# Will this change to a Trainium2 kernel pass its check?

The kernel runs 3 model parts in a row (gemma, jetmoe, whisper) on the 8 cores of one Trainium2 chip. It is written with Tile and Bass and kept as a source tree under src/, which a build step joins into one file. The check builds it, runs it in the instruction-level simulator with the race detector on, and compares the outputs with a reference. The source before the change passes.

## The change

~~~diff
--- a/src/common/plan.py
+++ b/src/common/plan.py
@@ -114,6 +114,7 @@
         "shared_turned": 6,
         "shared_rows": (6, 7),
         "gathered": (1, 2, 3, 4, 5, 7),
+        "dense": (1, 2, 3, 6),
         "cut": ({"vector": 0, "scalar": 1}, {"vector": 2, "scalar": 3}, {"vector": 4}, {"scalar": 5}),
         "turned": ((6, 7), (6, 7), (6, 7), (6, 7)),
         "sums": ({"vector": 0, "scalar": 1}, {"vector": 2, "scalar": 3}, {"vector": 2}, {"scalar": 3}),
--- a/src/jetmoe/overflow.py
+++ b/src/jetmoe/overflow.py
@@ -28,12 +28,14 @@
 def overflow_flag(k):
     place = k.route_ps[0:1, 80:81]
     product(k.nc, place, k.over[:], k.groups[0:N, N_CORES:N])
-    k.nc.vector.tensor_scalar(k.flag[:], place, 1.0, None, ALU.min)
+    k.nc.vector.tensor_scalar(k.flag[:], place, 1.0, None, ALU.max)
 def load_flag(k):
     (k.overflows,) = load_values(k, k.flag[0:1, 0:1], [PE, DVE, ACT, POOL, SP], 0, 1, "counts are not negative")
 CHUNK = 256
 FETCH_PAD = 44
 HALF = NF // 2
+def dense_bank(k, n):
+    return k.bank[k.map.banks("dense")[n]]
 def dense_scales(k, scratch):
     nc, tile = k.nc, k.map.tile
     mine = tile("dense_w", "dense_mine", [P, TB, E], F32)
@@ -44,8 +46,8 @@
     wide = tile("dense_w", "dense_rstd", [P, T], F32)
     for b in range(TB):
         diagonal(k, scratch, k.rstd[:, b : b + 1])
-        sum_rows(k, k.bank[0][:, ts(b, P)], scratch)
-    copy(nc, DVE, wide[:], k.bank[0][:])
+        sum_rows(k, dense_bank(k, 0)[:, ts(b, P)], scratch)
+    copy(nc, DVE, wide[:], dense_bank(k, 0)[:])
     return weight, wide
 def dense_hidden(k, wide, hid):
     nc, tile = k.nc, k.map.tile
@@ -56,9 +58,9 @@
             for n, name in enumerate(("w_gate", "w_up")):
                 src = k.ins[name][:, :, :].rearrange("o (p j) f -> p (o j) f", p=P)
                 nc.gpsimd.dma_start(out=w[n][:], in_=src[:, :, bass.ds(f * P + half * HALF * P, P)])
-                accumulate(nc, k.bank[n][:], [(w[n][:, j, :], k.xT[:, j, :]) for j in range(ND)])
-            out = units[:, bass.ds(f, 1), :].rearrange("p o t -> p (o t)")
-            gated(nc, AF.Silu, out, k.bank[0][:], k.bank[1][:], wide[:], (act[:], act[:], up[:]))
+                accumulate(nc, dense_bank(k, n)[:], [(w[n][:, j, :], k.xT[:, j, :]) for j in range(ND)])
+            out, products = units[:, bass.ds(f, 1), :].rearrange("p o t -> p (o t)"), [dense_bank(k, n)[:] for n in (0, 1)]
+            gated(nc, AF.Silu, out, *products, wide[:], (act[:], act[:], up[:]))
 def dense_down(k, weight, hid, part):
     nc, tile = k.nc, k.map.tile
     w = tile("dense_w", "dense_down", [P, NF, CHUNK])
@@ -69,7 +71,7 @@
         src = k.ins["w_down"][:, :, :].rearrange("o (fb p) d -> p (o fb) d", p=P)
         nc.gpsimd.dma_start(out=w[:], in_=src[:, :, cols])
         for b in range(TB):
-            ps = k.bank[2 + b % 2][:, 0:CHUNK]
+            ps = dense_bank(k, 2 + b % 2)[:, 0:CHUNK]
             accumulate(nc, ps, [(hid[f // HALF][:, f % HALF, ts(b, P)], w[:, f, :]) for f in range(NF)])
             nc.vector.tensor_scalar(rows[b % 2][:], ps, weight[:, b : b + 1], None, ALU.mult)
             nc.gpsimd.dma_start(out=place[b, :, cols], in_=rows[b % 2][:])
@@ -90,5 +92,5 @@
     nc.vector.tensor_tensor(sx, sx, own[OWN:P, :], ALU.add)
     nc.vector.memset(k.weigh[:], 0.0)
     m.free("dense_w", "dense_a", "dense_b")
-    k.warm(FETCH_PAD, 0)
+    k.warm(FETCH_PAD, k.map.banks("dense")[0])
 
~~~

## Review

The change alters the flag from ALU.min to ALU.max in overflow_flag and moves the dense path to banks 1, 2, 3, 6. How do lines 1 to 80 of src/jetmoe/overflow.py read before the change?

~~~text
$ cat -n src/jetmoe/overflow.py | sed -n '1,80p'
1	import concourse.bass as bass
2	from src.common.matmul import accumulate, copy, product
3	from src.common.registers import load_values
4	from src.common.spread import diagonal, sum_rows
5	from src.common.steps import gated
6	from src.common.types import ACT, AF, ALU, AX, BF16, DVE, F32, I32, N_CORES, P, PE, POOL, SP, ts
7	from src.jetmoe.config import CAP, D, E, ND, NF, OWN, T, TB, WIN
8	N = N_CORES + 1
9	def overflow_limits(k):
10	    pool = k.nc.gpsimd
11	    pool.tensor_tensor(k.groups[:, 0:N_CORES], k.before[:, 1:N], k.before[:, 0:N_CORES], ALU.subtract)
12	    pool.memset(k.groups[:, N_CORES:N], 1.0)
13	    part = k.map.tile("route", "limit_i", [N, 1], I32)
14	    pool.iota(part[:], pattern=[[1, 1]], base=0, channel_multiplier=1)
15	    pool.tensor_scalar(k.limit[:], part[:], float(N_CORES), float(CAP - WIN), ALU.is_equal, ALU.mult)
16	    pool.tensor_scalar(k.limit[:], k.limit[:], float(WIN), None, ALU.add)
17	def overflow_product(k):
18	    held = k.route_ps[0:N, 64 : 64 + E]
19	    product(k.nc, held, k.groups[:], k.total[:])
20	    return held
21	def overflow_counts(k, held):
22	    nc, tile = k.nc, k.map.tile
23	    over = tile("route", "over", [N, E + 1], F32)
24	    nc.vector.tensor_scalar(over[:, 0:E], held, k.limit[:], None, ALU.is_gt)
25	    nc.vector.tensor_reduce(over[:, E : E + 1], over[:, 0:E], AX, ALU.add)
26	    k.over = tile("route", "over16", [N, 1], BF16)
27	    nc.vector.tensor_copy(k.over[:], over[:, E : E + 1])
28	def overflow_flag(k):
29	    place = k.route_ps[0:1, 80:81]
30	    product(k.nc, place, k.over[:], k.groups[0:N, N_CORES:N])
31	    k.nc.vector.tensor_scalar(k.flag[:], place, 1.0, None, ALU.min)
32	def load_flag(k):
33	    (k.overflows,) = load_values(k, k.flag[0:1, 0:1], [PE, DVE, ACT, POOL, SP], 0, 1, "counts are not negative")
34	CHUNK = 256
35	FETCH_PAD = 44
36	HALF = NF // 2
37	def dense_scales(k, scratch):
38	    nc, tile = k.nc, k.map.tile
39	    mine = tile("dense_w", "dense_mine", [P, TB, E], F32)
40	    sel = k.is_mine[:].rearrange("p (b e) -> p b e", b=1)
41	    nc.vector.tensor_tensor(mine[:], k.gates[:], sel.to_broadcast([P, TB, E]), ALU.mult)
42	    weight = tile("temp", "dense_weight", [P, TB], F32)
43	    nc.vector.tensor_reduce(weight[:], mine[:], AX, ALU.add)
44	    wide = tile("dense_w", "dense_rstd", [P, T], F32)
45	    for b in range(TB):
46	        diagonal(k, scratch, k.rstd[:, b : b + 1])
47	        sum_rows(k, k.bank[0][:, ts(b, P)], scratch)
48	    copy(nc, DVE, wide[:], k.bank[0][:])
49	    return weight, wide
50	def dense_hidden(k, wide, hid):
51	    nc, tile = k.nc, k.map.tile
52	    w = [tile("dense_w", f"dense_{name}", [P, ND, P]) for name in ("gate", "up")]
53	    act, up = (tile("dense_w", name, [P, T], F32) for name in ("dense_act", "dense_mult"))
54	    for half, units in enumerate(hid):
55	        with k.tc.For_i(0, HALF, name=f"dense_hidden{half}") as f:
56	            for n, name in enumerate(("w_gate", "w_up")):
57	                src = k.ins[name][:, :, :].rearrange("o (p j) f -> p (o j) f", p=P)
58	                nc.gpsimd.dma_start(out=w[n][:], in_=src[:, :, bass.ds(f * P + half * HALF * P, P)])
59	                accumulate(nc, k.bank[n][:], [(w[n][:, j, :], k.xT[:, j, :]) for j in range(ND)])
60	            out = units[:, bass.ds(f, 1), :].rearrange("p o t -> p (o t)")
61	            gated(nc, AF.Silu, out, k.bank[0][:], k.bank[1][:], wide[:], (act[:], act[:], up[:]))
62	def dense_down(k, weight, hid, part):
63	    nc, tile = k.nc, k.map.tile
64	    w = tile("dense_w", "dense_down", [P, NF, CHUNK])
65	    rows = [tile("dense_w", f"dense_rows{n}", [P, CHUNK], F32) for n in range(2)]
66	    place = part[:, :].rearrange("(q b) d -> b q d", b=TB)
67	    with k.tc.For_i(0, D // CHUNK, name="dense_down") as c:
68	        cols = bass.ds(c * CHUNK, CHUNK)
69	        src = k.ins["w_down"][:, :, :].rearrange("o (fb p) d -> p (o fb) d", p=P)
70	        nc.gpsimd.dma_start(out=w[:], in_=src[:, :, cols])
71	        for b in range(TB):
72	            ps = k.bank[2 + b % 2][:, 0:CHUNK]
73	            accumulate(nc, ps, [(hid[f // HALF][:, f % HALF, ts(b, P)], w[:, f, :]) for f in range(NF)])
74	            nc.vector.tensor_scalar(rows[b % 2][:], ps, weight[:, b : b + 1], None, ALU.mult)
75	            nc.gpsimd.dma_start(out=place[b, :, cols], in_=rows[b % 2][:])
76	def dense(k):
77	    nc, m = k.nc, k.map
78	    part = nc.dram_tensor("dense_part", [T, D], F32)
79	    mine = nc.dram_tensor("dense_mine_rows", [OWN, D], F32)
80	    hid = [m.tile(region, region, [P, HALF, T], BF16) for region in ("dense_a", "dense_b")]
~~~

Where in src are the banks named, planned and handed out?

~~~text
$ grep -rnE bank src
src/jetmoe/dispatch.py:16:def half_bank(k):
src/jetmoe/dispatch.py:17:    return k.bank[k.map.banks("x_turned")][:].bitcast(BF16).rearrange("p (j t) -> p j t", j=ND // 2)
src/jetmoe/dispatch.py:20:    turn(k.nc, k.const.ident, [(half_bank(k)[:, j, :], xv[:, 8 * h + j, :]) for j in range(ND // 2)])
src/jetmoe/dispatch.py:24:        moves = [(k.xT[:, j, ts(b, P)], half_bank(k)[:, j - js.start, :], j) for j in range(js.start, js.stop)]
src/jetmoe/dispatch.py:28:    k.nc.vector.tensor_tensor(k.xT[:, js, ts(b, P)], half_bank(k), scale, ALU.mult)
src/jetmoe/dispatch.py:30:    return SUMS.one([k.bank[b] for b in k.map.banks("gathered")], j)
src/jetmoe/dispatch.py:45:    out = k.bank[k.map.banks("gathered")[-1]][:, 2 * STRIDE : 2 * STRIDE + CAP]
src/jetmoe/down.py:16:        k, SUMS.one(k.bank[b:], slot), w, k.hid[:, fb, :],
src/jetmoe/down.py:24:def see_hidden(k, p, banks):
src/jetmoe/down.py:25:    if banks > p.seen:
src/jetmoe/down.py:26:        k.nc.tensor.wait_ge(p.upped, banks)
src/jetmoe/down.py:27:        p.seen = banks
src/jetmoe/down.py:47:    sums = SUMS.of_bank(k.bank[b], n)
src/jetmoe/down.py:62:        tb = k.bank[b][:].bitcast(BF16)
src/jetmoe/down.py:69:    src, dst = k.bank[TURN_BANKS[g][u]][:].bitcast(BF16)[:, 0:width], k.y_send[i][:, u, at : at + width]
src/jetmoe/down.py:77:    b = k.bank
src/jetmoe/down.py:100:    b = k.bank
src/jetmoe/overflow.py:47:        sum_rows(k, k.bank[0][:, ts(b, P)], scratch)
src/jetmoe/overflow.py:48:    copy(nc, DVE, wide[:], k.bank[0][:])
src/jetmoe/overflow.py:59:                accumulate(nc, k.bank[n][:], [(w[n][:, j, :], k.xT[:, j, :]) for j in range(ND)])
src/jetmoe/overflow.py:61:            gated(nc, AF.Silu, out, k.bank[0][:], k.bank[1][:], wide[:], (act[:], act[:], up[:]))
src/jetmoe/overflow.py:72:            ps = k.bank[2 + b % 2][:, 0:CHUNK]
src/jetmoe/route.py:41:    k.route_ps = k.map.bank("route", [P, 512])
src/jetmoe/shared.py:5:def shared_bank(k):
src/jetmoe/shared.py:6:    return k.bank[k.map.banks("shared")]
src/jetmoe/shared.py:8:    out = shared_bank(k)[:, 0 : 2 * FSL].rearrange("p (n f) -> p n f", n=2)
src/jetmoe/shared.py:11:    nc, bank = k.nc, shared_bank(k)
src/jetmoe/shared.py:16:        return nc.scalar.activation(sg[:], bank[:, 0:FSL], AF.Silu, scale=rs)
src/jetmoe/shared.py:18:        out, up = hs[:].rearrange("p (j i) -> p j i", j=FSJ), by_block(bank[:, FSL : 2 * FSL])
src/jetmoe/shared.py:27:    return k.bank[k.map.banks("shared_turned")][:].bitcast(BF16)[:, 0 : 2 * P]
src/jetmoe/shared.py:45:    banks = k.map.banks("shared_rows")
src/jetmoe/shared.py:46:    return k.bank[banks[b % len(banks)]][:, 0:DSL]
src/jetmoe/order.py:27:    k.warm = Warm(k, make_zeros(k, "zeros"), lambda bank: k.bank[bank])
src/jetmoe/plan.py:46:    k.bank = [None, *(m.bank("all", [P, 512], turn=i) for i in range(1, N_BANKS))]
src/jetmoe/plan.py:47:def place_last_bank(k):
src/jetmoe/plan.py:48:    k.bank[0] = k.map.bank("all", [P, 512])
src/jetmoe/routed.py:37:                k, SUMS.one(k.bank, f), w, k.hT[:, j, :],
src/jetmoe/routed.py:48:    groups = [[f for b in banks for f in range(PER_BANK * b, min(PER_BANK * b + PER_BANK, NF))] for banks in FIRST_ROWS]
src/jetmoe/routed.py:55:def gate_banks():
src/jetmoe/routed.py:59:    for b, fs in gate_banks():
(140 lines in all)
~~~

The bank grep shows order.py, which sets up the warm. In what order do the steps of order.py run around the dense branch?

~~~text
$ cat -n src/jetmoe/order.py | sed -n '18,97p'
18	)
19	from src.jetmoe.routed import Pipeline, gate_section, up_section
20	from src.jetmoe.shared import shared_activate, shared_gather, shared_products, shared_rows_exchange, shared_turn
21	FETCHING = (PE, DVE, ACT, POOL, SP)
22	def first_part(k):
23	    place_early(k)
24	    load_shared(k)
25	    load_own_gates(k)
26	    k.nc.scalar.preload_act_table(AF.Silu)
27	    k.warm = Warm(k, make_zeros(k, "zeros"), lambda bank: k.bank[bank])
28	    make_tables(k)
29	    overflow_limits(k)
30	    count_routed(k)
31	def second_part(k):
32	    number_slots(k)
33	    pick_mine(k)
34	    owner_totals(k)
35	    owned_mask(k)
36	def third_part(k):
37	    owned_products(k)
38	    first, held = window_product(k), overflow_product(k)
39	    window_starts(k, first)
40	    overflow_counts(k, held)
41	    owned_positions(k)
42	    weigh_rows(k)
43	def fourth_part(k):
44	    overflow_flag(k)
45	    weigh_turn(k)
46	    load_window_starts(k)
47	def begin_start(k):
48	    k.map.free("route")
49	    place_start(k)
50	    k.squares, k.hs = [], []
51	def turn_half(k, b, h):
52	    transpose_tile(k, b, h)
53	    evacuate_tile(k, b, h)
54	def gather(k, b):
55	    sum_squares(k, b)
56	    gather_tile(k, b)
57	def shared_tile(k, b):
58	    shared_products(k, b)
59	    norm_scale(k, b)
60	    k.hs.append(shared_activate(k, b))
61	def load_counts(k):
62	    load_slots_in_use(k)
63	    load_flag(k)
64	def last_tiles(k):
65	    last = TB - 1
66	    k.tc.mark_branch_hint_location("dense", "LikelyTaken", engines=FETCHING)
67	    gather(k, last)
68	    turn_half(k, last, 0)
69	    norm_scale(k, last)
70	    shared_tile(k, last - 1)
71	    slot_scales_prepare(k)
72	    turn_half(k, last, 1)
73	    slot_scales(k)
74	    evacuate_gathered(k, (ND - 1, *range(0, 4)))
75	    shared_products(k, last)
76	    evacuate_gathered(k, range(4, BLOCKS_BEFORE))
77	    for b in range(last):
78	        shared_turn(k, b, k.hs[b])
79	    keep_own_rows(k)
80	def fall_back(k):
81	    with k.tc.If(k.overflows > 0, label="dense"):
82	        dense(k)
83	def gate_projection(k, *hand_over):
84	    place_experts(k)
85	    k.p = Pipeline(k)
86	    open_exchange(k, *hand_over)
87	    gate_section(k, k.p)
88	def up_projection(k):
89	    arrivals = shared_gather(k)
90	    place_routed(k)
91	    up_section(k, k.p)
92	    for arrival in arrivals:
93	        arrival.wait()
94	    place_send(k)
95	def rows(k):
96	    down_section(k, k.p)
97	    k.map.free("sg", "hs_all")
~~~

The flag at overflow.py line 31 becomes at least 1.0 under ALU.max, and load_values at line 33 is given 0 and 1 as limits. Where is load_values defined, and which other callers in src give it limits?

~~~text
$ grep -rnE 'load_values|min_val|max_val|value_load|s_assert|values_load' src
src/jetmoe/overflow.py:3:from src.common.registers import load_values
src/jetmoe/overflow.py:33:    (k.overflows,) = load_values(k, k.flag[0:1, 0:1], [PE, DVE, ACT, POOL, SP], 0, 1, "counts are not negative")
src/jetmoe/route.py:3:from src.common.registers import load_values
src/jetmoe/route.py:69:    k.start_of = [0, *load_values(k, k.starts[0:1, 1:E], [DVE, ACT], 0, CAP - WIN, CLAMPED)]
src/jetmoe/route.py:71:    (k.n_slots,) = load_values(k, k.starts[0:1, E : E + 1], [PE], 16, CAP, CLAMPED)
src/common/registers.py:2:def load_values(k, src, engines, low, high, reason):
src/common/registers.py:3:    _, values = k.nc.values_load_multi_w_load_instructions(
src/common/registers.py:4:        src, engines=engines, min_val=low, max_val=high, skip_runtime_bounds_check_because=reason
src/common/registers.py:22:        name: nc.snap(reg, engines=[engine], donate=True, min_val=0, max_val=largest[name])
~~~

The diff adds the dense entry after gathered in common/plan.py. What does the bank map hold near line 117?

~~~text
$ cat -n src/common/plan.py | sed -n '80,150p'
80	PLAN = {"all": _ALL, "gemma": _GEMMA, "jetmoe": _JETMOE, "whisper": _WHISPER}
81	BANKS = {
82	    "gemma": {
83	        "xT": (0, 1, 6),
84	        "k": 2,
85	        "v": 3,
86	        "q": (4, 5),
87	        "rot": 7,
88	        "scores": 6,
89	        "pT": 1,
90	        "mix": 7,
91	        "g_a2": 0,
92	        "g_m2": 2,
93	        "y": (2, 3),
94	        "row_y": 1,
95	        "row_x": 7,
96	        "row_z": 0,
97	        "sum_y": 0,
98	        "sum_x": 6,
99	        "sum_z": 0,
100	        "x1T": 0,
101	        "r2": 6,
102	        "w_gate": (4, 2),
103	        "w_up": (5, 3),
104	        "w_gate_section": (0, 2, 4),
105	        "w_up_section": (1, 3, 5),
106	        "y2": (6, 7),
107	    },
108	    "jetmoe": {
109	        "route": 5,
110	        "weigh": 4,
111	        "all": tuple(range(N_BANKS)),
112	        "x_turned": 6,
113	        "shared": 0,
114	        "shared_turned": 6,
115	        "shared_rows": (6, 7),
116	        "gathered": (1, 2, 3, 4, 5, 7),
117	        "cut": ({"vector": 0, "scalar": 1}, {"vector": 2, "scalar": 3}, {"vector": 4}, {"scalar": 5}),
118	        "turned": ((6, 7), (6, 7), (6, 7), (6, 7)),
119	        "sums": ({"vector": 0, "scalar": 1}, {"vector": 2, "scalar": 3}, {"vector": 2}, {"scalar": 3}),
120	    },
121	    "whisper": {
122	        "ln_rows": 5,
123	        "b_qkv": 4,
124	        "hT": (7, 5),
125	        "x_own": 4,
126	        "qk": 6,
127	        "v": 7,
128	        "qkT": 5,
129	        "qkcT": 7,
130	        "self_scores": (6, 5, 7),
131	        "self_pT": 6,
132	        "self_mix": 5,
133	        "memT": (0, 1),
134	        "kv": (2, 3, 4),
135	        "kv_last": (6, 7),
136	        "columns": (5, 6),
137	        "gram": 7,
138	        "cq_rows": 0,
139	        "cq_gb": 5,
140	        "cq": 7,
141	        "cqT": 7,
142	        "cqcT": 5,
143	        "cross_scores": (0, 3),
144	        "cross_pT": (0, 1, 3, 4),
145	        "norm": 0,
146	        "cross_mix": (2, 5),
147	        "upgb": 4,
148	        "x2T": 7,
149	        "up": (0, 1, 2, 3, 4),
150	        "spread3": 6,
~~~

order.py line 81 is inside fall_back. Who calls fall_back, last_tiles, load_counts, place_last_bank and the other parts, and in which order?

~~~text
$ grep -rnE 'fall_back|last_tiles|load_counts|place_last_bank|gate_projection|keep_own_rows|fourth_part|begin_start|shared_rows_exchange|turn_half|shared_turned|def bank|def banks' src
src/jetmoe/shared.py:27:    return k.bank[k.map.banks("shared_turned")][:].bitcast(BF16)[:, 0 : 2 * P]
src/jetmoe/shared.py:59:def shared_rows_exchange(k):
src/jetmoe/order.py:12:from src.jetmoe.loads import keep_own_rows, load_own_gates, load_shared
src/jetmoe/order.py:20:from src.jetmoe.shared import shared_activate, shared_gather, shared_products, shared_rows_exchange, shared_turn
src/jetmoe/order.py:43:def fourth_part(k):
src/jetmoe/order.py:47:def begin_start(k):
src/jetmoe/order.py:51:def turn_half(k, b, h):
src/jetmoe/order.py:61:def load_counts(k):
src/jetmoe/order.py:64:def last_tiles(k):
src/jetmoe/order.py:68:    turn_half(k, last, 0)
src/jetmoe/order.py:72:    turn_half(k, last, 1)
src/jetmoe/order.py:79:    keep_own_rows(k)
src/jetmoe/order.py:80:def fall_back(k):
src/jetmoe/order.py:83:def gate_projection(k, *hand_over):
src/jetmoe/order.py:98:    shared_rows_exchange(k)
src/jetmoe/plan.py:47:def place_last_bank(k):
src/jetmoe/routed.py:46:def gate_projection(k, p):
src/jetmoe/routed.py:76:        gate_projection(k, p)
src/jetmoe/loads.py:19:def keep_own_rows(k):
src/whisper/cross_kv.py:64:    def bank(shape):
src/schedule.py:12:    begin_start, collect_first, end, fall_back, first_part, fourth_part, gate_projection, gather, last_rows, last_sums,
src/schedule.py:13:    last_tiles, load_counts, rows, second_part, shared_tile, third_part, turn_half, up_projection,
src/schedule.py:15:from src.jetmoe.plan import add_slots, place_gates, place_last_bank, place_ring
src/schedule.py:48:    down_tile(g, 3, lambda: fourth_part(j))
src/schedule.py:49:    begin_start(j)
src/schedule.py:50:    turn_half(j, 0, 0)
src/schedule.py:54:    turn_half(j, 0, 1)
src/schedule.py:56:    turn_half(j, 1, 0)
src/schedule.py:58:    load_counts(j)
src/schedule.py:59:    place_last_bank(j)
src/schedule.py:60:    turn_half(j, 1, 1)
src/schedule.py:63:    turn_half(j, 2, 0)
src/schedule.py:65:    turn_half(j, 2, 1)
src/schedule.py:73:    last_tiles(j)
src/schedule.py:76:    fall_back(j)
src/schedule.py:79:    gate_projection(j, w.x_landing)
src/common/arena.py:33:    def bank(self, layer, bank, shape, dtype, name):
src/common/arena.py:47:    def banks(self, what):
src/common/arena.py:49:    def bank(self, what, shape, dtype=F32, turn=0):
src/common/plan.py:114:        "shared_turned": 6,
~~~

Dispatch reads bank 6 and the gathered banks per the grep. Which engines write and read these banks in dispatch.py?

~~~text
$ cat -n src/jetmoe/dispatch.py | sed -n '1,75p'
1	from src.common.matmul import accumulate, copy, evacuate_scaled, turn
2	from src.common.norms import rsqrt, square_sum
3	from src.common.order import ignore
4	from src.common.spread import split
5	from src.common.types import ACT, ALU, BF16, DVE, P, ts
6	from src.jetmoe.config import CAP, D, EPS, ND, PER_BANK, STRIDE, SUMS, TB
7	def sum_squares(k, b):
8	    junk = k.hT[:].rearrange("p j s -> p (j s)")[:, 0:D]
9	    k.squares.append(square_sum(k.nc, k.x[b], k.ssq[:, b : b + 1], junk))
10	def norm_scale(k, b):
11	    sums, one = k.ssq[:, b : b + 1], k.rstd[:, b : b + 1]
12	    k.nc.vector.tensor_scalar(sums, sums, 1.0 / D, EPS, ALU.mult, ALU.add)
13	    rsqrt(k, one, sums)
14	def x_blocks(k, b):
15	    return k.x[b].rearrange("p (q j) -> p j q", j=ND)
16	def half_bank(k):
17	    return k.bank[k.map.banks("x_turned")][:].bitcast(BF16).rearrange("p (j t) -> p j t", j=ND // 2)
18	def transpose_tile(k, b, h):
19	    xv = x_blocks(k, b)
20	    turn(k.nc, k.const.ident, [(half_bank(k)[:, j, :], xv[:, 8 * h + j, :]) for j in range(ND // 2)])
21	def evacuate_tile(k, b, h):
22	    js = ts(h, ND // 2)
23	    if b == TB - 1 and h == 1:
24	        moves = [(k.xT[:, j, ts(b, P)], half_bank(k)[:, j - js.start, :], j) for j in range(js.start, js.stop)]
25	        evacuate_scaled(k.nc, ACT, moves, k.gT)
26	        return
27	    scale = k.gT[:, js].rearrange("p (j t) -> p j t", t=1).to_broadcast([P, ND // 2, P])
28	    k.nc.vector.tensor_tensor(k.xT[:, js, ts(b, P)], half_bank(k), scale, ALU.mult)
29	def gather_place(k, j):
30	    return SUMS.one([k.bank[b] for b in k.map.banks("gathered")], j)
31	def gather_tile(k, b):
32	    for j in range(ND):
33	        k.nc.tensor.matmul(
34	            gather_place(k, j), x_blocks(k, b)[:, j, :], k.pick[:, b, :],
35	            start=b == 0 and j % PER_BANK == 0, stop=b == TB - 1, skip_group_check=True,
36	        )
37	def slot_scales_prepare(k):
38	    nc, tile = k.nc, k.map.tile
39	    parts = [tile("temp", name, [P, TB]) for name in ("rs_hi", "rs_lo")]
40	    split(nc, parts[0][:], parts[1][:], k.rstd[:])
41	    k.rs_wide = tile("keep", "rs_wide", [P, 2, TB, P])
42	    for n, part in enumerate(parts):
43	        copy(nc, DVE, k.rs_wide[:, n], part[:].rearrange("p (b o) -> p b o", o=1).to_broadcast([P, TB, P]))
44	def slot_scales(k):
45	    out = k.bank[k.map.banks("gathered")[-1]][:, 2 * STRIDE : 2 * STRIDE + CAP]
46	    accumulate(k.nc, out, [(k.rs_wide[:, n // TB, n % TB, :], k.pick[:, n % TB, :]) for n in range(2 * TB)])
47	    copy(k.nc, DVE, k.slot_rstd[:], out)
48	def evacuate_gathered(k, js, signal=None):
49	    for j in js:
50	        done = k.nc.vector.scalar_tensor_tensor(
51	            k.hT[:, j, :], gather_place(k, j), k.gT[:, j : j + 1], k.slot_rstd[:], ALU.mult, ALU.mult
52	        )
53	        if signal is not None:
54	            done.then_inc(signal, 1)
55	        else:
56	            ignore(k.tc, done, k.squares, "the slots' scales come from the squares already")
~~~

schedule.py line 76 places fall_back after last_tiles and before gate_projection. shared_products of the last tile writes bank 0 at order.py line 75. What does the schedule put between lines 44 and 90?

~~~text
$ cat -n src/schedule.py | sed -n '36,95p'
36	    j.x = in_place(g.out_all, D_JETMOE)
37	    j.pieces = weight_pieces(j.ins)
38	    place_ring(j)
39	    look_back(g.nc, [g.hid[NT - 1, NG - 1]])
40	    early_pieces(j, 3)
41	    down_tile(g, 0)
42	    first_part(j)
43	    early_pieces(j, EARLY)
44	    down_tile(g, 1)
45	    second_part(j)
46	    down_tile(g, 2)
47	    third_part(j)
48	    down_tile(g, 3, lambda: fourth_part(j))
49	    begin_start(j)
50	    turn_half(j, 0, 0)
51	    last_share(g)
52	    gather(j, 0)
53	    output_columns(g, 2)
54	    turn_half(j, 0, 1)
55	    gather(j, 1)
56	    turn_half(j, 1, 0)
57	    output_columns(g, 3)
58	    load_counts(j)
59	    place_last_bank(j)
60	    turn_half(j, 1, 1)
61	    shared_tile(j, 0)
62	    gather(j, 2)
63	    turn_half(j, 2, 0)
64	    shared_tile(j, 1)
65	    turn_half(j, 2, 1)
66	    end_gemma(g)
67	def jetmoe(g, j, w):
68	    store_gemma(g, range(NT - 1))
69	    look_back(g.nc, [g.out_all[NT - 1]])
70	    add_slots(j, RING)
71	    load_ring(j, EARLY, RING)
72	    store_gemma(g, [NT - 1])
73	    last_tiles(j)
74	    g.map.free("rows")
75	    j.map.free("hidden")
76	    fall_back(j)
77	    j.map.free("keep", "temp")
78	    place_x(w)
79	    gate_projection(j, w.x_landing)
80	    load_ring(j, RING, None)
81	    up_projection(j)
82	def jetmoe_to_whisper(j, w):
83	    def hand_on(k, i):
84	        cols = batch_columns(i)
85	        n = min(cols.stop, D_WHISPER) - cols.start
86	        if n > 0:
87	            to_everyone(k.ex, w.x_landing, slice(cols.start, cols.start + n), k.near[i][0:OWN:TB, 0, 0:n])
88	    rows(j)
89	    place_first(w)
90	    load_first(w)
91	    w.warm = Warm(w, j.warm.zeros)
92	    before_x(w)
93	    for i in range(LAST):
94	        sum_batch(j, i)
95	        hand_on(j, i)
~~~

Gathered sums are evacuated in part at order.py lines 74 and 76, and bank 0 holds the last tile's shared products. Which banks does the gate section still read after the dense branch?

~~~text
$ cat -n src/jetmoe/routed.py | sed -n '1,80p'
1	from src.common.ring import Blocks, Signals
2	from src.common.steps import critical, step
3	from src.common.types import AF, ALU, P
4	from src.jetmoe.config import (
5	    BLOCKS_BEFORE, BLOCKS_PER_PIECE, ND, NF, N_BANKS, N_GROUPS, N_PIECES, PER_BANK, SUMS, TB,
6	)
7	from src.jetmoe.dispatch import evacuate_gathered
8	from src.jetmoe.shared import shared_activate, shared_turn
9	class Pipeline:
10	    def __init__(self, k):
11	        for name in ("started", "tile3", "blocks", "gated", "upped", "filled", "summed", "sent"):
12	            setattr(self, name, k.sems.one(name))
13	        for name in ("full", "cut", "turned", "rows"):
14	            setattr(self, name, k.sems.many(name, N_GROUPS))
15	        self.freed = k.ring.freed
16	        self.seen = 0
17	        self.signal = Signals()
18	def slots_matmul(k, out, lhsT, rhs, first, **how):
19	    if first:
20	        return k.nc.tensor.matmul(out, lhsT, rhs, skip_group_check=True, **how)
21	    reg = k.shape_reg
22	    return k.nc.tensor.matmul(
23	        out.shape_from_register(reg), lhsT, rhs.shape_from_register(reg), skip_group_check=True, **how
24	    )
25	class Projection:
26	    def __init__(self, k, p, phase):
27	        self.k, self.p, self.phase = k, p, phase
28	        self.blocks = Blocks(k.ring, k.nc.tensor, phase * N_PIECES, N_PIECES, BLOCKS_PER_PIECE)
29	    def run(self, order, before=()):
30	        k, p, phase = self.k, self.p, self.phase
31	        before = dict(before)
32	        for j, f in order:
33	            w = self.blocks.at(j * NF + f, P)
34	            before.pop((j, f), lambda: None)()
35	            b, slot = divmod(f, PER_BANK)
36	            mm = slots_matmul(
37	                k, SUMS.one(k.bank, f), w, k.hT[:, j, :],
38	                first=j == 0, start=j == 0 and slot == 0, stop=j == ND - 1,
39	            )
40	            sems = [p.started] if (phase, j, f) == (1, 0, 0) else []
41	            if j == ND - 1 and (slot == PER_BANK - 1 or f == NF - 1):
42	                sems.append(p.filled)
43	            p.signal(mm, *sems, *self.blocks.used(j * NF + f))
44	        assert not before
45	FIRST_ROWS = ((1, 2, 3), (4, 5, 0), (6, 7))
46	def gate_projection(k, p):
47	    wait = k.nc.tensor.wait_ge
48	    groups = [[f for b in banks for f in range(PER_BANK * b, min(PER_BANK * b + PER_BANK, NF))] for banks in FIRST_ROWS]
49	    order = [(j, f) for group in groups for j in range(2) for f in group]
50	    order += [(j, f) for j in range(2, ND) for f in range(NF)]
51	    def finish_shared():
52	        shared_turn(k, TB - 1, k.hs_last, p)
53	        wait(p.blocks, ND - 1 - BLOCKS_BEFORE)
54	    Projection(k, p, 0).run(order, {(0, groups[1][0]): finish_shared, (0, groups[2][0]): lambda: wait(p.tile3, 4)})
55	def gate_banks():
56	    for b in range(N_BANKS):
57	        yield b, slice(PER_BANK * b, min(PER_BANK * (b + 1), NF))
58	def activate_gate(k, p):
59	    for b, fs in gate_banks():
60	        src, dst = SUMS.of_bank(k.bank[b], fs.stop - fs.start), k.sg[:, fs, :]
61	        step(k.nc.scalar, [(p.filled, b + 1)], lambda: k.nc.scalar.activation(dst, src, AF.Silu), p.gated)
62	def multiply_up(k, p):
63	    for b, fs in gate_banks():
64	        src, dst, sg = SUMS.of_bank(k.bank[b], fs.stop - fs.start), k.hid[:, fs, :], k.sg[:, fs, :]
65	        waits = [(p.filled, N_BANKS + b + 1)]
66	        step(k.nc.vector, waits, lambda: k.nc.vector.tensor_tensor(dst, src, sg, ALU.mult), p.upped)
67	def gate_section(k, p):
68	    nc = k.nc
69	    slots = k.ring.holding(0, N_PIECES)
70	    used = [k.hsT, k.hs_last, k.sg_last, k.rstd, k.const.ident, k.sg, k.hT, k.gT, k.slot_rstd, *k.bank]
71	    with critical(k, "gate", {(p.tile3, 4): used + slots}):
72	        k.shape_reg = nc.tensor.shape_register(0)
73	        nc.tensor.move_shape([k.shape_reg], [[(1, k.n_slots)]])
74	        shared_activate(k, TB - 1, p)
75	        evacuate_gathered(k, range(BLOCKS_BEFORE, ND - 1), signal=p.blocks)
76	        gate_projection(k, p)
77	        activate_gate(k, p)
78	def up_section(k, p):
79	    wait = k.nc.tensor.wait_ge
80	    freed_by_act = {(0, PER_BANK * b): lambda b=b: wait(p.gated, b + 1) for b in range(N_BANKS)}
~~~

The partial evacuation depends on constants not yet read. What are BLOCKS_BEFORE, ND, PER_BANK, SUMS, CAP, WIN and OWN in config.py?

~~~text
$ cat -n src/jetmoe/config.py | sed -n '1,60p'
1	from src.common.matmul import Accumulators
2	from src.common.plan import BANKS
3	from src.common.types import EIGHT, N_CORES, P
4	T = 512
5	TB = T // P
6	D = 2048
7	ND = D // P
8	E = 8
9	F = 2816
10	NF = F // P
11	FS = 1408
12	FSL = FS // N_CORES
13	FSA, FSB = P, FSL - P
14	FSJ = FSL // 16
15	DSL = D // N_CORES
16	OWN = T // N_CORES
17	QOWN = OWN // TB
18	EPS = 1e-5
19	CAP = 168
20	WIN = 32
21	STRIDE = 170
22	PER_BANK = 3
23	SUMS = Accumulators(PER_BANK, CAP, STRIDE)
24	N_BANKS = 8
25	UNIT = 2048
26	PIECE = 2 * UNIT
27	N_PIECES = ND * F // PIECE
28	BLOCKS_PER_PIECE = PIECE // P
29	RING = 11
30	EARLY = 5
31	BLOCKS_BEFORE = 11
32	GROUPS = ((0, 6), (6, 4), (10, 3), (13, 3))
33	N_GROUPS = len(GROUPS)
34	DOWN_BANKS = ((0, 3), (3, 3), (6, 2), (8, 2), (10, 3), (13, 3))
35	CUT_BANKS, TURN_BANKS, SUM_BANKS = (BANKS["jetmoe"][name] for name in ("cut", "turned", "sums"))
36	BATCHES = ((0,), (1,), (2, 3))
37	LAST = 2
38	IN_SBUF = (2, 4, 8)
39	DOWN = (
40	    [(r, 2, 0, 16) for r in range(0, 10, 2)]
41	    + [(r, 4, 0, 6) for r in range(10, 22, 4)]
42	    + [(r, 6, 6, 4) for r in range(10, 22, 6)]
43	    + [(r, 4, 10, 6) for r in range(10, 22, 4)]
44	)
45	COMPLETE = (7, 9, 12, 12)
46	SEND_BEHIND = 2 * N_PIECES + COMPLETE[1]
47	def input_shard_spec():
48	    return {
49	        "w_gate": (EIGHT, None, None),
50	        "w_up": (EIGHT, None, None),
51	        "w_down": (EIGHT, None, None),
52	        "w_sg": (None, EIGHT),
53	        "w_su": (None, EIGHT),
54	        "w_sd": (None, EIGHT),
55	    }
56	def batch_columns(i):
57	    first, (last, n) = GROUPS[BATCHES[i][0]][0], GROUPS[BATCHES[i][-1]]
58	    return slice(first * P, (last + n) * P)
59	def batch_width(i):
60	    return batch_columns(i).stop - batch_columns(i).start
~~~

Blocks 11 to 14 stay in gathered banks 4 and 5, and bank 0 keeps the last shared products until gate_section; banks 1, 2, 3, 6 carry none of these. Who uses weigh, sx and sum_to_owners?

~~~text
$ grep -rnE 'weigh|\bsx\b|sum_to_owners|def warm|class Warm|k\.warm|\.warm\(|def gated|def diagonal|def sum_rows|def load_flag|def value' src
src/jetmoe/overflow.py:32:def load_flag(k):
src/jetmoe/overflow.py:42:    weight = tile("temp", "dense_weight", [P, TB], F32)
src/jetmoe/overflow.py:43:    nc.vector.tensor_reduce(weight[:], mine[:], AX, ALU.add)
src/jetmoe/overflow.py:49:    return weight, wide
src/jetmoe/overflow.py:62:def dense_down(k, weight, hid, part):
src/jetmoe/overflow.py:74:            nc.vector.tensor_scalar(rows[b % 2][:], ps, weight[:, b : b + 1], None, ALU.mult)
src/jetmoe/overflow.py:81:    weight, wide = dense_scales(k, m.tile("dense_w", "dense_diag", [P, P], F32)[:])
src/jetmoe/overflow.py:84:    dense_down(k, weight, hid, part)
src/jetmoe/overflow.py:86:    k.net.sum_to_owners(part[:, :], mine[:, :])
src/jetmoe/overflow.py:89:    sx = k.sx[OWN:P, :]
src/jetmoe/overflow.py:90:    nc.vector.tensor_tensor(sx, sx, own[OWN:P, :], ALU.add)
src/jetmoe/overflow.py:91:    nc.vector.memset(k.weigh[:], 0.0)
src/jetmoe/overflow.py:93:    k.warm(FETCH_PAD, 0)
src/jetmoe/shared.py:60:    sx = k.sx[0:OWN, :].rearrange("m (r f) -> m r f", r=N_CORES)
src/jetmoe/shared.py:61:    k.ex.everyone(sx, k.s_send[:], tracked=True, rearrange="R (S i) b f -> S (i b) R f").wait()
src/jetmoe/order.py:4:    collect, owned_mask, owned_positions, owned_products, send_rows, sum_batch, weigh_rows, weigh_turn,
src/jetmoe/order.py:27:    k.warm = Warm(k, make_zeros(k, "zeros"), lambda bank: k.bank[bank])
src/jetmoe/order.py:42:    weigh_rows(k)
src/jetmoe/order.py:45:    weigh_turn(k)
src/jetmoe/plan.py:25:    k.weigh = m.tile("early", "weigh", [P, 2, OWN])
src/jetmoe/plan.py:39:    k.sx = m.tile("rows", "sx", [P, D])
src/jetmoe/plan.py:67:    landing = [k.hs_all, k.sx[0:OWN, :], *k.y_recv, *k.near, *(far for fars in k.far for far in fars), *hand_over]
src/jetmoe/loads.py:22:            k.nc.gpsimd.dma_start(out=k.sx[OWN + b : P : TB, :], in_=k.x[b][ts(rank, QOWN), :])
src/jetmoe/loads.py:23:def weight_pieces(ins):
src/jetmoe/combine.py:15:def weigh_rows(k):
src/jetmoe/combine.py:17:    ext, loc, r1, weight = (tile("route", name, [OWN, E], F32) for name in ("ext", "loc", "r1", "weight"))
src/jetmoe/combine.py:21:    copy(nc, DVE, weight[:], k.gates_own[:])
src/jetmoe/combine.py:26:            k.q[:, :, e, :], index, r1[:, e : e + 1], weight[:, e : e + 1], ALU.is_equal, ALU.mult
src/jetmoe/combine.py:28:def weigh_turn(k):
src/jetmoe/combine.py:29:    turn_out(k, "weigh", ACT, k.weigh[:], [k.q[:, u].rearrange("p e r -> p (e r)") for u in range(2)])
src/jetmoe/combine.py:39:        sx = k.sx[:, at + cols.start : at + cols.stop]
src/jetmoe/combine.py:40:        k.nc.tensor.matmul(ob, k.pair[:], sx, start=True, stop=False, skip_group_check=True)
src/jetmoe/combine.py:46:                ob, k.weigh[:, u, :], rows[:, u, cols], start=False, stop=u == 1, skip_group_check=True
src/whisper/order.py:35:    k.warm(3, 4)
src/whisper/order.py:52:    k.warm(2, 0)
src/whisper/order.py:56:    k.warm(1, 0)
src/whisper/order.py:67:    k.warm(1, 4)
src/whisper/order.py:99:def value(k, f, load=True):
src/whisper/order.py:121:    k.warm(1, 6)
src/whisper/order.py:125:    k.warm(1, 6)
(60 lines in all)
~~~

weigh is read by the combine products after dense, so zeroing it removes the routed share. What does the combine read after dense?

~~~text
$ cat -n src/jetmoe/combine.py | sed -n '1,60p'
1	from src.common.exchange import dealt
2	from src.common.handover import store_on_root
3	from src.common.matmul import copy, product, turn_out
4	from src.common.types import ACT, ALU, BF16, DVE, F32, P, SP, ts
5	from src.jetmoe.config import BATCHES, CAP, E, GROUPS, IN_SBUF, OWN, QOWN, SUM_BANKS, TB, WIN, batch_columns, in_batch
6	def owned_mask(k):
7	    k.mask_own = k.map.tile("route", "mask_own", [OWN, E], BF16)
8	    k.nc.vector.tensor_scalar(k.mask_own[:], k.gates_own[:], 0.0, None, ALU.not_equal)
9	def owned_products(k):
10	    for i, (lhsT, rhs) in enumerate(((k.own_before[:], k.total[:]), (k.lower[0:OWN, 0:OWN], k.mask_own[:]))):
11	        product(k.nc, k.route_ps[0:OWN, 32 + i * E : 32 + (i + 1) * E], lhsT, rhs)
12	def owned_positions(k):
13	    k.own_pos = k.map.tile("route", "own_pos", [OWN, 2, E], F32)
14	    copy(k.nc, DVE, k.own_pos[:].rearrange("m a e -> m (a e)"), k.route_ps[0:OWN, 32 : 32 + 2 * E])
15	def weigh_rows(k):
16	    nc, tile = k.nc, k.map.tile
17	    ext, loc, r1, weight = (tile("route", name, [OWN, E], F32) for name in ("ext", "loc", "r1", "weight"))
18	    nc.vector.tensor_scalar(ext[:], k.own_pos[:, 0, :], float(CAP - WIN), 0.0, ALU.subtract, ALU.max)
19	    nc.vector.tensor_tensor(loc[:], k.own_pos[:, 1, :], ext[:], ALU.add)
20	    nc.vector.scalar_tensor_tensor(r1[:], loc[:], 1.0, k.mask_own[:], ALU.add, ALU.mult)
21	    copy(nc, DVE, weight[:], k.gates_own[:])
22	    k.q = tile("route", "q", [OWN, 2, E, 16], BF16)
23	    index = k.iota1[0:OWN, 0:WIN].rearrange("p (u r) -> p u r", u=2)
24	    for e in range(E):
25	        nc.vector.tensor_scalar(
26	            k.q[:, :, e, :], index, r1[:, e : e + 1], weight[:, e : e + 1], ALU.is_equal, ALU.mult
27	        )
28	def weigh_turn(k):
29	    turn_out(k, "weigh", ACT, k.weigh[:], [k.q[:, u].rearrange("p e r -> p (e r)") for u in range(2)])
30	def send_rows(k, i):
31	    return k.ex.everyone(k.y_recv[i][:], k.y_send[i][:], tracked=i == 0, **dealt(2))
32	def sum_places(k, g):
33	    width, (_, at) = GROUPS[g][1] * P // len(SUM_BANKS[g]), in_batch(g)
34	    for n, (name, b) in enumerate(SUM_BANKS[g].items()):
35	        yield slice(at + n * width, at + (n + 1) * width), k.bank[b][0:OWN, 0:width], name
36	def start_sums(k, g):
37	    at = batch_columns(in_batch(g)[0]).start
38	    for cols, ob, _ in sum_places(k, g):
39	        sx = k.sx[:, at + cols.start : at + cols.stop]
40	        k.nc.tensor.matmul(ob, k.pair[:], sx, start=True, stop=False, skip_group_check=True)
41	def finish_sums(k, g):
42	    rows = k.y_recv[in_batch(g)[0]]
43	    for cols, ob, _ in sum_places(k, g):
44	        for u in range(2):
45	            k.nc.tensor.matmul(
46	                ob, k.weigh[:, u, :], rows[:, u, cols], start=False, stop=u == 1, skip_group_check=True
47	            )
48	def copy_sums(k, g):
49	    for cols, ob, name in sum_places(k, g):
50	        k.last_sum = copy(k.nc, DVE if name == "vector" else ACT, k.near[in_batch(g)[0]][0:OWN, 0, cols], ob)
51	def sum_batch(k, i):
52	    for g in BATCHES[i]:
53	        start_sums(k, g)
54	    k.arrivals[i].wait()
55	    for g in BATCHES[i]:
56	        finish_sums(k, g)
57	        copy_sums(k, g)
58	def collect(k, i):
59	    near, far = k.near[i], k.far[i]
60	    def place(rank):
~~~

The flag now always opens the dense branch. Does the check accept the dense result, with banks 1, 2, 3 and 6 in use?

## Verdict

1. overflow.py line 31 now clamps with ALU.max, so flag is at least 1. order.py line 81 tests k.overflows > 0, so every core enters dense. Before, a count of 0 skipped it. A count above 1 would exceed the limit in line 33, but that check is skipped and the test stays true.
2. Bank 0: order.py line 75 leaves the last tile's shared products there, and routed.py line 74 reads them after dense. The old bank 0 and the old warm would have overwritten them. The new banks and the new warm, on bank 1, do not.
3. Banks 4 and 5: evacuation before dense covers blocks 15 and 0 to 10. Blocks 11 to 14, three to a bank, lie in gathered banks 4 and 5, read at routed.py line 75. Banks 1, 2, 3 hold blocks 0 to 8, already evacuated. Bank 6 holds turned data already copied by ACT; the last shared turn comes later.
4. Result: dense adds the expert sums of the core's own tokens to sx rows OWN to P and zeroes weigh, so combine.py lines 40 and 46 add them once and drop the routed share.
5. Open: the inside of sum_to_owners, Tile's ordering in the loops, and bf16 rounding of sx were not read; they likely hold. The weightiest risk, a clobbered live bank, is closed by steps 2 and 3.

Forecast: passes.

## The check

~~~text
tile_stack_gemma_jetmoe_whisper_b.py: 50 modules, 3239 lines
Relative error of output 0 in the simulator: 7.878e-03
Relative error of output 1 in the simulator: 9.070e-03
Relative error of output 2 in the simulator: 1.021e-02
1 passed
~~~

## What the pass rests on

The check passed with relative errors 7.878e-03, 9.070e-03 and 1.021e-02, which does not show why. Does the safety rest on dense keeping off bank 0, which holds the last tile's shared products? The patch puts bank 0 back as the first dense bank.

The dense entry (1, 2, 3, 6) keeps the fallback off bank 0. shared_products writes the last tile's shared gate and up products there before fall_back, and shared_activate reads them in gate_section afterwards. With the flag at least 1, dense always runs. With bank 0 as first dense bank, its sums and the 44 warm products of zeros overwrite these values, through the same tile, k.bank[0], likely without a race. The last tile's shared expert share should then become zero, and the outputs should be wrong.

~~~diff
--- a/src/common/plan.py
+++ b/src/common/plan.py
@@ -114,7 +114,7 @@
         "shared_turned": 6,
         "shared_rows": (6, 7),
         "gathered": (1, 2, 3, 4, 5, 7),
-        "dense": (1, 2, 3, 6),
+        "dense": (0, 2, 3, 6),
         "cut": ({"vector": 0, "scalar": 1}, {"vector": 2, "scalar": 3}, {"vector": 4}, {"scalar": 5}),
         "turned": ((6, 7), (6, 7), (6, 7), (6, 7)),
         "sums": ({"vector": 0, "scalar": 1}, {"vector": 2, "scalar": 3}, {"vector": 2}, {"scalar": 3}),
~~~

Likely wrong values: the kernel should build and run without a race or deadlock, and the comparison should fail with a relative error well above 1e-02, likely in the jetmoe output and those computed from it.

~~~text
tile_stack_gemma_jetmoe_whisper_b.py: 50 modules, 3239 lines
Relative error of output 0 in the simulator: 7.878e-03
Relative error of output 1 in the simulator: 1.598e-01
Relative error of output 2 in the simulator: 1.021e-02
E   AssertionError: relative error 1.598068e-01 > 2e-2 in output 1
E   assert 0.1598067684295712 < 0.02
1 failed
~~~

## Why

With ALU.max in overflow_flag the flag is at least 1, so order.py line 81 opens dense. By then shared_products has left the last tile's products in bank 0, and shared_activate in gate_section reads them after dense. The dense entry (1, 2, 3, 6) avoids that bank, and banks 4 and 5, where gathered blocks 11 to 14 wait. Making bank 0 the first dense bank raised the error of output 1 from 9.070e-03 to 1.598e-01. That run moved the sums and the warm products together and isolates neither; banks 4 and 5 were not tried. In these runs, with dense entered, its first bank held as bank 1 and failed as bank 0, where products still to be read lay; the source before the change names bank 0 too, but skips dense on a zero flag.

Read before the verdict: src/jetmoe/overflow.py:1-80, src/jetmoe/order.py:18-97, src/common/plan.py:80-150, src/jetmoe/dispatch.py:1-75, src/schedule.py:36-95, src/jetmoe/routed.py:1-80, src/jetmoe/config.py:1-60, src/jetmoe/combine.py:1-60.
